# Will this change to a Trainium2 kernel pass its check?

The kernel runs 3 model parts in a row (pe, gru, lumina) on the 8 cores of one Trainium2 chip. It is written with Tile and Bass and kept as a source tree under src/, which a build step joins into one file. The check builds it, runs it in the instruction-level simulator with the race detector on, and compares the outputs with a reference. The source before the change passes.

## The change

~~~diff
--- a/src/lumina/mod.py
+++ b/src/lumina/mod.py
@@ -5,11 +5,10 @@
 def vector(k, which, c=0, count=1):
     at = KC * which + c
     return k.sb.l_mod[:, :, :].rearrange("p r j -> p (r j)")[:, at : at + count]
-def condition(k, batch, bank, free):
+def condition(k, batch, bank):
     nc, sb = k.nc, k.sb
     ps = sb.bank_bf(bank)[:, 0:KC]
     batch.done(k.pe)
-    k.pe.after(*free)
     k.act.after(k.pe, k.pe.mark(nc.tensor.transpose(ps, sb.v_cond[:, :], sb.k_ident[0:KC, 0:KC])))
     nc.scalar.copy(sb.l_c1[:, :], ps)
     k.pool.after(k.act, k.act.mark(nc.scalar.activation(out=sb.l_th[:, :], in_=ps, func=ACT.Tanh, scale=0.5)))
--- a/src/pe/attention.py
+++ b/src/pe/attention.py
@@ -5,8 +5,8 @@
 BANKS_NARROW, BANKS_WIDE, BANKS_FIRST = banks.of("max")[:1], banks.of("max")[1:2], banks.of("max_first")[::2]
 BANKS_SCORE, BANKS_OUT, BANKS_EARLY = banks.of("score"), banks.of("out"), banks.of("tile")[:2]
 JOBS = [(j, h) for j in range(len(CHUNKS)) for h in range(2)]
-WAIT, SPARE = 2, 11
-EARLY = 2
+WAIT, SPARE = -3, 11
+EARLY = 1
 LATER = (1, 3)
 class State:
     def __init__(self, k, p):
--- a/src/pe/first.py
+++ b/src/pe/first.py
@@ -52,7 +52,7 @@
         for part in project.product(self.k, self.p, n, which, line):
             part()
     def values(self, n, line):
-        project.turn_values(self.k, self.p, n, (self.k.pool, self.k.silu))
+        project.turn_values(self.k, self.p, n, (self.k.act, self.tables[2]))
         project.values(self.k, self.p, n, line)
     def spread(self, *which):
         sb, c = self.k.sb, CHUNKS[LOCAL]
@@ -77,7 +77,8 @@
         k.cols = vectors.turn(k, self.loads.late, project.BANK_SPARE)
     def condition(self):
         k = self.k
-        k.silu = mod.condition(k, self.loads.cond, project.BANK_SPARE, (k.act, max(self.tables.values())))
+        k.pe.after(k.dve, self.vector)
+        k.silu = mod.condition(k, self.loads.cond, project.BANKS_PRODUCT[V])
         tables.use(k, tables.ATTENTION)
 def run(k, loads):
     f = First(k, loads)
@@ -97,64 +98,66 @@
     f.send(1, k.act)
     f.sums(2, 0, 1)
     f.root(2)
-    f.bias()
+    f.condition()
     f.scale(1)
     f.turn(1)
     f.keep(1)
     f.scale(2)
     f.turn(2)
     f.keep(2)
+    f.bias()
     f.gain()
     f.blank(2)
     f.spread()
     warm(k, project.BANK_SPARE, 3)
+    f.table()
+    f.spread(0)
     f.ready(0)
     f.product(0, K)
-    f.table()
-    f.spread(0)
     f.product(0, Q)
     f.angled(0, K)
+    f.table(0)
     f.product(0, V, k.dve)
     f.angled(0, Q)
-    f.table(0)
     f.spread(1)
+    f.blank(3, 4, 5, 6, 7)
     f.summed(0, K, k.act)
     f.summed(0, Q, k.dve)
     f.table(1)
-    f.condition()
-    f.blank(3, 4, 5, 6, 7)
     f.ready(1)
     f.product(1, K)
     f.product(1, Q)
     f.angled(1, K)
     f.summed(1, K, k.act)
     f.angled(1, Q)
+    f.product(1, V, k.dve)
     f.summed(1, Q, k.dve)
     f.blank(8, 9)
     consts.load_minus(k, loads.minus)
     vectors.load_late(k, loads.late)
-    s = attention.begin(k, f.p, f.n)
-    for part in project.product(k, f.p, 1, V, parts=4):
-        s.early(k, 1)
-        part()
     f.ready(2)
     f.product(2, K)
-    s.early(k, 1)
+    p = f.p
+    calls = lambda which, bank, free: project.product(k, p, 2, which, None, 4, bank, free)
+    part = calls(Q, project.BANKS_PRODUCT[V], lambda: p.raw[1, V])
+    s = attention.begin(k, p, f.n)
+    for i in range(2):
+        s.early(k, 1)
+        part[i]()
     f.angled(2, K)
+    part[2]()
+    part[3]()
     f.summed(2, K, k.act)
     loads.minus.done(k.pe)
-    s.early(k, 3)
+    s.early(k, 2)
     f.values(0, k.act)
     f.values(1, k.act)
-    p = f.p
     def queries():
         f.angled(2, Q)
         k.pe.after(*p.values[2])
         f.summed(2, Q, k.dve, project.BANK_SPARE)
-    calls = lambda which, bank, free: project.product(k, p, 2, which, None, 4, bank, free)
-    none = lambda: None
-    p.beside = (*calls(Q, project.BANKS_PRODUCT[V], lambda: p.raw[1, V]), none)
-    p.late = (*calls(V, project.BANK_SPARE, lambda: p.values[1]), lambda: f.values(2, k.act), queries)
+    p.beside = (*calls(V, project.BANK_SPARE, lambda: p.values[1]), lambda: None)
+    p.late = (lambda: f.values(2, k.act), lambda: None, queries)
     p.vectors = f.vectors
     return p, s
 
--- a/src/pe/layer.py
+++ b/src/pe/layer.py
@@ -17,12 +17,9 @@
     loads = Loads(k)
     k.x.open(k.pool, k.sb.x_open)
     consts.load(k, loads.consts)
-    load.x_and_weights(k, loads.x, loads.qkv)
     vectors.load_early(k, loads.early)
     tables.use(k, tables.GATES)
-    loads.qkv.done(k.sp)
-    load.angles(k, loads.angles)
-    load.condition(k, loads.cond)
+    load.x_and_weights(k, loads)
     return loads
 def run(k):
     nc, sb = k.nc, k.sb
--- a/src/pe/load.py
+++ b/src/pe/load.py
@@ -5,15 +5,15 @@
     x = k.ins["pe_x"][:, :]
     by_slot, by_block = x.rearrange("(i c b) d -> c b i d", c=CORES, b=16), x.rearrange("(i c b) d -> c i b d", c=CORES, b=16)
     return [by_slot[c, :, 0:8] for c in range(CORES)], [by_block[c, 8:10] for c in range(CORES)]
-def x_and_weights(k, tiles, weights):
-    block = lambda t: tiles[t].load(k.nc.sync, k.sb.pe_x[:, t - 1], k.ins["pe_x"][(7 + t) * P : (8 + t) * P, :])
-    weight = lambda i, name: weights.load(k.nc.sync, k.sb.w_qkv[:, i], k.ins[name][:, :].rearrange("(p k) n -> p k n", k=8))
-    tiles[0].load_own(k.nc.sync, k.sb.pe_xo[:, 0], own_rows(k)[0])
-    block(1)
-    block(2)
-    weight(1, "pe_w_k")
-    weight(0, "pe_w_q")
-    weight(2, "pe_w_v")
+def x_and_weights(k, loads):
+    loads.x[0].load_own(k.nc.sync, k.sb.pe_xo[:, 0], own_rows(k)[0])
+    loads.x[0].done(k.sp)
+    for t in (1, 2):
+        loads.x[t].load(k.nc.sync, k.sb.pe_x[:, t - 1], k.ins["pe_x"][(7 + t) * P : (8 + t) * P, :])
+    angles(k, loads.angles)
+    loads.cond.load(k.nc.sync, k.sb.v_cond[:, :], vectors.rows_of(k.ins["lumina_cond"]))
+    for i, name in ((1, "pe_w_k"), (0, "pe_w_q"), (2, "pe_w_v")):
+        loads.qkv.load(k.nc.sync, k.sb.w_qkv[:, i], k.ins[name][:, :].rearrange("(p k) n -> p k n", k=8))
 def last_rows(k, batch):
     batch.load_own(k.nc.sync, k.sb.pe_xo[0:32, 1], own_rows(k)[1])
 def angles(k, batch):
@@ -21,8 +21,6 @@
         src = k.ins[name][:, :]
         batch.load(k.nc.sync, k.sb.pe_angn2[:, i], src[1024:1280].rearrange("(t p) d -> p t d", p=P))
         batch.load(k.nc.sync, k.sb.pe_angn[:, i].rearrange("p t d -> p (t d)"), src[0:1024].rearrange("(p t) d -> p (t d)", t=8))
-def condition(k, batch):
-    batch.load(k.nc.sync, k.sb.v_cond[:, :], vectors.rows_of(k.ins["lumina_cond"]))
 def output_weights(k):
     src = k.ins["pe_w_o"][:, :].rearrange("(k p) n -> p k n", p=128)
     return [(f"w_o{i}", k.sb.w_o[:, 4 * i : 4 * i + 4], src[:, 4 * i : 4 * i + 4]) for i in range(2)]
~~~

## Review

The diff reorders the calls of run in src/pe/first.py, moves condition ahead of bias and drops the wait on the tables from mod.condition. Which lines of First define table, scale, turn, bias, gain, condition, spread and vector?

~~~text
$ cat -n src/pe/first.py | sed -n '1,80p'
1	from src.common import banks, consts, rope, tables, vectors
2	from src.common.warm import warm
3	from src.lumina import mod
4	from src.pe import attention, norm, project
5	from src.pe.config import CHUNKS, GATHERED, LOCAL, ORDER, by_block
6	from src.pe.project import K, Q, V
7	IDLE = (4, 1, 1)
8	BANKS_TILE = banks.of("tile")
9	def blank(k, i):
10	    sb, j, h = k.sb, i // 2 % 2, i % 2
11	    cols = slice(640 * j, 640 * j + 640)
12	    part, value = ((sb.pe_qa[64:128, h, cols], 0.0), (sb.pe_ka[64:128, h, cols], 1.0), (sb.pe_va[:, 5 * h : 5 * h + 5, 64:192], 1.0))[i // 4]
13	    k.pool.after(k.pool, k.pool.n)
14	    return k.pool.chain(k.nc.gpsimd.memset(part, value))
15	def gathered(table, cols):
16	    src, out = cols.rearrange("p (t i c h) -> p i c h t", t=8, i=8, c=8), []
17	    for i in GATHERED:
18	        first, blocks, at, n, _, _ = CHUNKS[i]
19	        dst = table[:, at : at + n].rearrange("p (c i h t) -> p i c h t", c=8, i=blocks, t=8)
20	        out.append((dst, src[:, first : first + blocks]))
21	    return out
22	class First:
23	    def __init__(self, k, loads):
24	        self.k, self.loads, self.n, self.p = k, loads, norm.Norm(), project.Chunks()
25	        self.angles, self.fold, self.make, self.tables = rope.Tables(k.sb.pe_angx, project.BANK_SPARE), project.Fold(), {}, {}
26	    def sums(self, t, *halves):
27	        norm.sums(self.k, self.n, t, self.loads.x[t], halves)
28	    def root(self, t):
29	        norm.root(self.k, self.n, t)
30	    def blank(self, *parts):
31	        for i in parts:
32	            self.p.blank = blank(self.k, i)
33	    def scale(self, t):
34	        norm.scale(self.k, self.n, t)
35	    def turn(self, t):
36	        norm.turn(self.k, self.n, t, BANKS_TILE[t], project.BANK_SPARE, IDLE[t])
37	    def send(self, i, line):
38	        norm.send(self.k, self.n, i, BANKS_TILE[norm.OWN], line)
39	    def keep(self, t):
40	        norm.keep(self.k, self.n, t, BANKS_TILE[t])
41	    def early(self):
42	        self.vector = vectors.turn_early(self.k, self.loads.early, project.BANKS_PRODUCT[V])
43	    def bias(self):
44	        project.fold_bias(self.k, self.fold, self.loads.qkv, self.vector)
45	    def gain(self):
46	        project.fold_gain(self.k, self.fold, self.vector)
47	    def ready(self, n):
48	        for pair in self.fold.scaled:
49	            self.k.pe.after(*pair)
50	        norm.ready(self.k, self.n, self.k.pe, ORDER[n])
51	    def product(self, n, which, line=None):
52	        for part in project.product(self.k, self.p, n, which, line):
53	            part()
54	    def values(self, n, line):
55	        project.turn_values(self.k, self.p, n, (self.k.pool, self.k.silu))
56	        project.values(self.k, self.p, n, line)
57	    def spread(self, *which):
58	        sb, c = self.k.sb, CHUNKS[LOCAL]
59	        tables = (sb.pe_cosT, sb.pe_sinT)
60	        self.loads.angles.done(self.k.pool)
61	        if which:
62	            jobs = [(sb.pe_angn[:, a], lambda cols, a=a: gathered(tables[a], cols)) for a in which]
63	        else:
64	            jobs = [(sb.pe_angn2[:, a], lambda cols, a=a: [(by_block(tables[a], c), cols.rearrange("p (i c b) -> p i c b", c=8, b=16))]) for a in range(2)]
65	        self.make[which] = self.angles.spread(self.k, jobs)
66	    def table(self, *which):
67	        mark = self.make[which]()
68	        for n in (1, 2) if which else (0,):
69	            self.tables[n] = mark
70	    def angled(self, n, which):
71	        project.angled(self.k, self.p, n, self.tables[n], which)
72	    def summed(self, n, which, line, bank=None):
73	        project.summed(self.k, self.p, n, which, line, bank)
74	    def vectors(self):
75	        k = self.k
76	        self.p.turns[2, Q].hold(k.pe)
77	        k.cols = vectors.turn(k, self.loads.late, project.BANK_SPARE)
78	    def condition(self):
79	        k = self.k
80	        k.silu = mod.condition(k, self.loads.cond, project.BANK_SPARE, (k.act, max(self.tables.values())))
~~~

Lines 66 to 69 and 79 to 80 show tables holding ACT marks of the bank wait that the diff drops; line 36 gives BANK_SPARE to turn, line 42 gives BANKS_PRODUCT[V] to early, line 55 gives turn_values a wait that the diff alters. Which banks are these, and which waits do turn_values, product and fold_bias in src/pe/project.py set?

~~~text
$ cat -n src/pe/project.py | sed -n '1,80p'
1	from src.common import banks, rope
2	from src.common.names import ACT, P
3	from src.pe import norm
4	from src.pe.config import CHUNKS, KC, ORDER
5	Q, K, V = range(3)
6	BANKS_PRODUCT, BANKS_TURN, BANK_SPARE = [banks.of(n) for n in ("q", "k", "v")], banks.of("pair"), banks.of("spare")
7	BY_ACT = (0, 1)
8	class Fold:
9	    scaled, columns = (), 0
10	def fold_bias(k, f, weights, early):
11	    nc, sb = k.nc, k.sb
12	    weights.done(k.pe)
13	    k.pe.after(k.dve, early)
14	    ps = sb.bank(BANKS_PRODUCT[Q])
15	    for i in range(3):
16	        for c in range(KC):
17	            nc.tensor.matmul(ps[:, i : i + 1], lhsT=sb.w_qkv[:, i, c], rhs=sb.v_ba[:, c : c + 1], start=(c == 0), stop=False)
18	        inst = nc.tensor.matmul(ps[:, i : i + 1], lhsT=sb.v_bqkv[:, i], rhs=sb.k_ones[0:1, 0:1], start=False, stop=True)
19	    f.columns = k.pe.mark(inst)
20	def fold_gain(k, f, early):
21	    nc, sb = k.nc, k.sb
22	    for line in (k.act, k.dve):
23	        line.after(k.pe, f.columns)
24	        line.after(k.dve, early)
25	    nc.vector.tensor_copy(sb.v_cqk[:, :], sb.bank(BANKS_PRODUCT[Q])[:, 0:3])
26	    for c in range(KC):
27	        w, gain = sb.w_qkv[:, :, c], sb.v_gaf[:, c : c + 1]
28	        if c in BY_ACT:
29	            by_act = nc.scalar.activation(out=w, in_=w, func=ACT.Copy, scale=gain)
30	        else:
31	            by_dve = nc.vector.tensor_scalar_mul(w, w, gain)
32	    f.scaled = (k.act, k.act.mark(by_act)), (k.dve, k.dve.mark(by_dve))
33	class Chunks:
34	    def __init__(self):
35	        self.raw, self.read, self.turns, self.turned, self.values = {}, {}, {}, {}, {}
36	def raw(k, n, which):
37	    cols = CHUNKS[ORDER[n]][3]
38	    return (k.sb.pe_vb[:, n % 2] if which == V else k.sb.pe_qb[:, n % 2, which])[:, 0:cols]
39	def product(k, s, n, which, line=None, parts=1, bank=None, free=None):
40	    nc, sb, i, each = k.nc, k.sb, ORDER[n], KC // parts
41	    ps = sb.bank(BANKS_PRODUCT[which] if bank is None else bank)[:, 0 : CHUNKS[i][3]]
42	    def part(first):
43	        if n and not first:
44	            k.pe.after(*(free() if free else s.raw[n - 1, which]))
45	        for c in range(first, first + each):
46	            inst = nc.tensor.matmul(ps, lhsT=sb.w_qkv[:, which, c], rhs=norm.columns(k, i, c), start=(c == 0), stop=(c == KC - 1))
47	        if first + each == KC:
48	            out(inst)
49	    def out(inst):
50	        copier, dst, bias = line or k.act, raw(k, n, which), sb.v_cqk[:, which : which + 1]
51	        copier.after(k.pe, k.pe.mark(inst))
52	        copier.after(*s.read.get((n - 2, which), (k.act, 0)))
53	        if copier is k.act:
54	            inst = nc.scalar.activation(out=dst, in_=ps, func=ACT.Identity, bias=bias, scale=1.0)
55	        else:
56	            inst = nc.vector.tensor_scalar_add(dst, ps, bias)
57	        s.raw[n, which] = copier, copier.mark(inst)
58	    return [lambda at=at: part(at) for at in range(0, KC, each)]
59	def angled(k, s, n, tables, which):
60	    sb = k.sb
61	    _, _, t0, cols, _, _ = CHUNKS[ORDER[n]]
62	    before = s.turns.get((n - 1, which))
63	    k.dve.after(k.act, tables)
64	    s.read[n, which] = k.dve, rope.products(
65	        k, raw(k, n, which), s.raw[n, which], sb.pe_cosT[:, t0 : t0 + cols], sb.pe_sinT[:, t0 : t0 + cols],
66	        sb.pe_t1[:, which, 0:cols], sb.pe_t2[:, which, 0:cols], before.turned if before else None,
67	    )
68	def summed(k, s, n, which, line, bank=None):
69	    sb = k.sb
70	    _, _, t0, cols, _, _ = CHUNKS[ORDER[n]]
71	    dst, before = (sb.pe_qa, sb.pe_ka)[which], s.turns.get((n - 1, which))
72	    if before:
73	        before.hold(k.pe)
74	    outs = [(slice(64 * h, 64 * h + 64), dst[0:64, h, t0 : t0 + cols], line) for h in range(2)]
75	    bank = BANKS_TURN[which] if bank is None else bank
76	    s.turns[n, which] = rope.add(k, s.read[n, which][1], bank, cols, sb.pe_t1[:, which, 0:cols], sb.pe_t2[:, which, 0:cols], outs)
77	def turn_values(k, s, n, free):
78	    _, _, _, cols, _, _ = CHUNKS[ORDER[n]]
79	    ps = k.sb.bank_bf(BANK_SPARE)[:, 0:cols]
80	    k.pe.after(*free)
~~~

The lines of First name norm.sums, norm.turn, norm.keep and norm.scale, and line 36 passes IDLE, whose entries 4, 1, 1 stand in line 7. Which lines of src/pe/norm.py wait for the x loads, and on which bank and engine do turn and its warm-up run?

~~~text
$ cat -n src/pe/norm.py | sed -n '1,80p'
1	from src.common import consts
2	from src.common.names import ALU, CORES, P
3	from src.common.warm import warm
4	from src.pe.config import CHUNKS, EPS, GATHERED, KC, LOCAL
5	OWN, LAST = 0, (1, 2)
6	class Norm:
7	    def __init__(self):
8	        self.sums, self.stats, self.roots, self.rows, self.turned, self.copied = {}, {}, {}, {}, {}, {}
9	def rows_of(k, t):
10	    return k.sb.pe_x[:, t - 1] if t else k.sb.pe_xo[:, 0]
11	def sums(k, s, t, x_batch, halves):
12	    x_batch.done(k.dve)
13	    for half in halves:
14	        s.sums[t] = k.dve.mark(k.nc.vector.bn_stats(k.sb.v_st[:, t, half], rows_of(k, t)[:, 512 * half : 512 * half + 512]))
15	def root(k, s, t):
16	    nc, sb, rs = k.nc, k.sb, k.sb.v_rs[:, t : t + 1]
17	    k.dve.after(k.dve, s.sums[t])
18	    s.stats[t] = k.dve.mark(nc.vector.bn_aggr(sb.v_mv[:, t], sb.v_st[:, t].rearrange("p a b -> p (a b)")))
19	    k.pool.after(k.dve, s.stats[t])
20	    k.pool.chain(nc.gpsimd.tensor_scalar_add(rs, sb.v_mv[:, t, 1:2], EPS))
21	    s.roots[t] = k.pool.mark(consts.inverse_root(k, rs, 1))
22	def scale(k, s, t):
23	    nc, sb = k.nc, k.sb
24	    k.dve.after(k.pool, s.roots[t])
25	    k.dve.after(k.dve, s.stats[t])
26	    s.rows[t] = k.dve.mark(
27	        nc.vector.tensor_scalar(out=sb.pe_hn[:, t], in0=rows_of(k, t), scalar1=sb.v_mv[:, t, 0:1], scalar2=sb.v_rs[:, t : t + 1], op0=ALU.subtract, op1=ALU.mult)
28	    )
29	def turned_rows(k, bank):
30	    return k.sb.bank_bf(bank).rearrange("p (k t) -> p k t", k=KC)
31	def turn(k, s, t, bank, spare, idle):
32	    ps = turned_rows(k, bank)
33	    warm(k, spare, idle)
34	    k.pe.after(k.dve, s.rows[t])
35	    for c in range(KC):
36	        inst = k.nc.tensor.transpose(ps[:, c], k.sb.pe_hn[:, t, c:1024:KC], k.sb.k_ident[:, :])
37	    s.turned[t] = k.pe.mark(inst)
38	def send(k, s, i, bank, line):
39	    nc, sb = k.nc, k.sb
40	    line.after(k.pe, s.turned[OWN])
41	    if i:
42	        line.after(*s.copied[OWN, i - 1])
43	    copy = nc.scalar.copy if line is k.act else nc.vector.tensor_copy
44	    first, blocks = CHUNKS[i][:2]
45	    src = turned_rows(k, bank).rearrange("p k (b i) -> p k i b", i=8)[:, :, first : first + blocks]
46	    s.copied[OWN, i] = line, line.mark(copy(sb.pe_hs[:, i].rearrange("p k (i b) -> p k i b", b=16), src))
47	    k.pool.after(*s.copied[OWN, i])
48	    k.x.gather(f"h{i}", inputs(k, i).rearrange("p r k t -> p r (k t)"), sb.pe_hs[:, i].rearrange("p k t -> p (k t)"))
49	def keep(k, s, t, bank):
50	    _, blocks, _, _, _, _ = CHUNKS[LOCAL]
51	    dst = k.sb.pe_hT2[:, :, :].rearrange("p k (c i b) -> p k i c b", c=CORES, i=blocks)[:, :, t - LAST[0]]
52	    k.act.after(k.pe, s.turned[t])
53	    s.copied[t] = k.act, k.act.mark(k.nc.scalar.copy(dst, turned_rows(k, bank).rearrange("p k (c b) -> p k c b", b=16)))
54	def inputs(k, i):
55	    return (k.sb.pe_hT0, k.sb.pe_hT1)[i][:, :, :, :]
56	def columns(k, i, c):
57	    return inputs(k, i)[:, :, c] if i in GATHERED else k.sb.pe_hT2[:, c]
58	def ready(k, s, line, i):
59	    if i in GATHERED:
60	        k.x.arrived(line, f"h{i}")
61	    for t in () if i in GATHERED else LAST:
62	        line.after(*s.copied[t])
~~~

Lines 43 and 44 of project.py give product at n of 0 no wait on its bank, so condition's ACT reads of BANKS_PRODUCT[V] need another guard; line 14 of project.py puts bias on the Q bank. Hazards: bank sharing, lost spare wait, lost silu wait, SP blocking, late Q and V order. Who uses silu, BANK_SPARE and banks.of?

~~~text
$ grep -rnE 'silu|banks\.of|def of|def warm|"spare"|def turn_early|def turn\b|BANK_SPARE|\.beside|\.late\b|WAIT\b|EARLY\b|SPARE\b' src
src/main.py:19:        self.gains = self.x2_moved = self.silu = self.blank = 0
src/pe/first.py:8:BANKS_TILE = banks.of("tile")
src/pe/first.py:25:        self.angles, self.fold, self.make, self.tables = rope.Tables(k.sb.pe_angx, project.BANK_SPARE), project.Fold(), {}, {}
src/pe/first.py:35:    def turn(self, t):
src/pe/first.py:36:        norm.turn(self.k, self.n, t, BANKS_TILE[t], project.BANK_SPARE, IDLE[t])
src/pe/first.py:55:        project.turn_values(self.k, self.p, n, (self.k.pool, self.k.silu))
src/pe/first.py:77:        k.cols = vectors.turn(k, self.loads.late, project.BANK_SPARE)
src/pe/first.py:80:        k.silu = mod.condition(k, self.loads.cond, project.BANK_SPARE, (k.act, max(self.tables.values())))
src/pe/first.py:89:    warm(k, project.BANK_SPARE, 3)
src/pe/first.py:110:    warm(k, project.BANK_SPARE, 3)
src/pe/first.py:135:    vectors.load_late(k, loads.late)
src/pe/first.py:153:        f.summed(2, Q, k.dve, project.BANK_SPARE)
src/pe/first.py:156:    p.beside = (*calls(Q, project.BANKS_PRODUCT[V], lambda: p.raw[1, V]), none)
src/pe/first.py:157:    p.late = (*calls(V, project.BANK_SPARE, lambda: p.values[1]), lambda: f.values(2, k.act), queries)
src/pe/norm.py:31:def turn(k, s, t, bank, spare, idle):
src/pe/output.py:4:BANKS, BANK_B, BANKS_OWN, BANKS_NORM, BANKS_NORM_B = (banks.of(name) for name in ("wo", "wo_b", "own", "norm", "norm_b"))
src/pe/layer.py:13:        self.early, self.late, self.consts, self.minus, self.qkv = (Batch(tc, n) for n in ("early", "late", "consts", "minus", "qkv"))
src/pe/layer.py:49:            k.mod = mod.columns(k, k.silu, (j,))
src/pe/layer.py:59:    h2 = output.run(k, own.mark, lambda count: warm(k, banks.of("warm_wo"), count))
src/pe/mlp.py:6:BANKS, BANKS_DOWN, BANK_LAST = banks.of("up"), banks.of("down"), banks.of("down_last")
src/pe/mlp.py:63:    def turn(self, chunks):
src/pe/project.py:6:BANKS_PRODUCT, BANKS_TURN, BANK_SPARE = [banks.of(n) for n in ("q", "k", "v")], banks.of("pair"), banks.of("spare")
src/pe/project.py:79:    ps = k.sb.bank_bf(BANK_SPARE)[:, 0:cols]
src/pe/project.py:90:    src = k.sb.bank_bf(BANK_SPARE)[:, 0:cols].rearrange("p (t h e) -> p t h e", h=2, e=64)
src/pe/attention.py:5:BANKS_NARROW, BANKS_WIDE, BANKS_FIRST = banks.of("max")[:1], banks.of("max")[1:2], banks.of("max_first")[::2]
src/pe/attention.py:6:BANKS_SCORE, BANKS_OUT, BANKS_EARLY = banks.of("score"), banks.of("out"), banks.of("tile")[:2]
src/pe/attention.py:8:WAIT, SPARE = 2, 11
src/pe/attention.py:9:EARLY = 2
src/pe/attention.py:15:        self.score_ring, self.early_ring = softmax.Pass(BANKS_SCORE), softmax.Pass(BANKS_EARLY)
src/pe/attention.py:19:            first, second, finish = max_units(k, self, job, i < EARLY)
src/pe/attention.py:20:            self.first += first if i < EARLY else []
src/pe/attention.py:21:            units = second if i < EARLY else [unit for pair in zip(first, second) for unit in pair]
src/pe/attention.py:102:    for call in p.beside:
src/pe/attention.py:110:        if i < len(p.late):
src/pe/attention.py:111:            p.late[i]()
src/pe/attention.py:112:        if i == len(p.late):
src/pe/attention.py:115:        while maxes and len(maxes) > beside - (i + 1 - WAIT) * beside / (len(units) - SPARE - WAIT):
src/gru/layer.py:24:    g, late = entry.g, output.Output(k, 2, 1, banks.of("late"))
src/gru/layer.py:27:        warm(k, banks.of("warm_gru"), 2)
src/gru/layer.py:37:        self.k, self.g, self.part = k, g, output.Output(k, 0, 2, (banks.of("early"),))
(77 lines in all)
~~~

Lines 102 to 115 of src/pe/attention.py show where beside and late calls run and where WAIT sets the pace; WAIT of -3 acts at line 115, EARLY of 1 at lines 19 to 21. In what order do the early units run?

~~~text
$ cat -n src/pe/attention.py | sed -n '1,80p'
1	from src.common import banks, softmax
2	from src.common.names import AXIS, P
3	from src.pe.config import CHUNKS, ORDER, SCALE, TILES
4	PIECES = ((0, 512), (512, 768))
5	BANKS_NARROW, BANKS_WIDE, BANKS_FIRST = banks.of("max")[:1], banks.of("max")[1:2], banks.of("max_first")[::2]
6	BANKS_SCORE, BANKS_OUT, BANKS_EARLY = banks.of("score"), banks.of("out"), banks.of("tile")[:2]
7	JOBS = [(j, h) for j in range(len(CHUNKS)) for h in range(2)]
8	WAIT, SPARE = 2, 11
9	EARLY = 2
10	LATER = (1, 3)
11	class State:
12	    def __init__(self, k, p):
13	        self.p = p
14	        self.narrow, self.wide, self.wide_first = (softmax.Pass(slots) for slots in (BANKS_NARROW, BANKS_WIDE, BANKS_FIRST))
15	        self.score_ring, self.early_ring = softmax.Pass(BANKS_SCORE), softmax.Pass(BANKS_EARLY)
16	        self.rows, self.scored, self.weighed, self.inverse, self.divided = {}, {}, {}, {}, {}
17	        self.first, self.maxes, row = [], [], None
18	        for i, job in enumerate(JOBS):
19	            first, second, finish = max_units(k, self, job, i < EARLY)
20	            self.first += first if i < EARLY else []
21	            units = second if i < EARLY else [unit for pair in zip(first, second) for unit in pair]
22	            at = 0 if i == 1 else 2
23	            self.maxes += [*units[:at], *([row] if row else []), *units[at:]]
24	            row = finish
25	        self.maxes += [lambda: None, row]
26	    def early(self, k, count):
27	        for _ in range(count):
28	            self.first.pop(0)()
29	def max_units(k, s, job, early):
30	    sb, nc = k.sb, k.nc
31	    j, h = job
32	    _, _, t0, n, _, _ = CHUNKS[j]
33	    tiles = n // P
34	    m, marks = sb.pe_m1[:, h, 0:tiles], []
35	    def unit(t, i):
36	        k0, width = PIECES[i]
37	        if (t, i) == (0, 0):
38	            s.p.turns[ORDER.index(j), 0].hold(k.pe)
39	        ring = ((s.early_ring if early else s.narrow), (s.wide if s.score_ring.count else s.wide_first))[i]
40	        softmax.max_unit(k, ring, sb.pe_qa[:, h, t0 + t * P : t0 + (t + 1) * P], sb.pe_ka[:, h], k0, width, sb.pe_m2[:, h, t, i : i + 1])
41	        if (t, i) == (tiles - 1, 1):
42	            k.dve.after(*ring.read[ring.count - 1])
43	            marks.append(k.dve.mark(nc.vector.reduce_max(out=m, in_=sb.pe_m2[:, h, 0:tiles], axis=AXIS.X)))
44	    def finish():
45	        s.rows[job] = k.act, softmax.max_rows(k, m, marks[0], tiles, s.narrow, sb.pe_qa[64:65, h, t0 : t0 + n], k.act)
46	    return [lambda t=t: unit(t, 0) for t in range(tiles)], [lambda t=t: unit(t, 1) for t in range(tiles)], finish
47	def units_of(job):
48	    tiles = 512 // CHUNKS[job[0]][3]
49	    return [(job, t, tiles) for t in range(0, TILES, tiles)]
50	def score(k, s, job, t, tiles):
51	    sb, (j, h) = k.sb, job
52	    _, _, t0, n, _, _ = CHUNKS[j]
53	    probs = (sb.pe_PT0, sb.pe_PT1)[h]
54	    if t == 0:
55	        k.pe.after(*s.rows[job])
56	    free = (k.pe, s.weighed.get((j - 1, h, t + tiles - 1)))
57	    keys = [sb.pe_ka[:, h, u * P : (u + 1) * P] for u in range(t, t + tiles)]
58	    s.scored[job, t] = softmax.score_unit(k, s.score_ring, sb.pe_qa[:, h, t0 : t0 + n], keys, n, SCALE, probs[:, t : t + tiles, 0:n], free)
59	def value(k, s, job, t, tiles):
60	    sb, (j, h) = k.sb, job
61	    n = CHUNKS[j][3]
62	    probs = (sb.pe_PT0, sb.pe_PT1)[h]
63	    if t == 0:
64	        k.pe.after(k.dve, s.divided.get((j - 1, h)))
65	    for u in range(t, t + tiles):
66	        s.weighed[j, h, u] = softmax.value_unit(k, sb.bank(BANKS_OUT[h])[:, 0:n], sb.pe_va[:, u, h * P : h * P + P], probs[:, u, 0:n], s.scored[job, t], u == 0, u == TILES - 1)
67	def invert(k, s, job):
68	    sb, (j, h) = k.sb, job
69	    n = CHUNKS[j][3]
70	    mine, sums = softmax.halves(h == 1)
71	    k.act.after(k.pe, s.weighed[j, h, TILES - 1])
72	    k.act.after(k.dve, s.divided.get((j - 1, h)))
73	    k.act.chain(softmax.log(k, sb.pe_ln[mine, 0:n], sb.bank(BANKS_OUT[h])[sums, 0:n]))
74	    s.inverse[job] = k.act.mark(softmax.inverse(k, sb.pe_rl[mine, 0:n], sb.pe_ln[mine, 0:n]))
75	def divide(k, s, job):
76	    sb, (j, h) = k.sb, job
77	    _, _, _, n, each, own = CHUNKS[j]
78	    mine = softmax.halves(h == 1)[0]
79	    src = sb.bank(BANKS_OUT[h])[mine, 0:n].rearrange("p (c w) -> p c w", w=each)
80	    rec = sb.pe_rl[mine, 0:n].rearrange("p (c w) -> p c w", w=each)
~~~

Lines 18 to 24 with EARLY of 1 send the second job's narrow units to the narrow ring of line 39, and line 22 still sets the first job's row ahead of the second job's units. Lines 102 to 115, printed by the grep only in part, hold the order of beside, late and maxes. Which calls does the loop run, and does it start scores before their banks are free?

~~~text
$ cat -n src/pe/attention.py | sed -n '80,140p'
80	    rec = sb.pe_rl[mine, 0:n].rearrange("p (c w) -> p c w", w=each)
81	    k.dve.after(k.act, s.inverse[job])
82	    s.divided[job] = k.dve.mark(k.nc.vector.tensor_mul(sb.pe_mix[mine, :, own : own + each], src, rec))
83	    if h == 1:
84	        k.pool.after(k.dve, s.divided[job])
85	        k.x.scatter(f"mix{j}", sb.pe_mixall[:, :, own : own + each], sb.pe_mix[:, :, own : own + each])
86	def begin(k, p, n):
87	    for which in range(2):
88	        p.turns[1, which].hold(k.pe)
89	    k.pe.after(k.pool, p.blank)
90	    for pair in n.copied.values():
91	        k.pe.after(*pair)
92	    return State(k, p)
93	def run(k, p, s, behind_projections, after_maxes):
94	    for n in (0, 2):
95	        p.turns[n, 1].hold(k.pe)
96	    for n, which in ((1, 0), (2, 1)):
97	        k.pe.after(*p.raw[n, which])
98	    k.pe.after(*s.early_ring.read[s.early_ring.count - 1])
99	    maxes = s.maxes
100	    units = [unit for job in JOBS for unit in units_of(job)]
101	    later, last = {}, []
102	    for call in p.beside:
103	        maxes.pop(0)()
104	        call()
105	    k.pe.after(*s.wide_first.read[s.wide_first.count - 1])
106	    beside = len(maxes)
107	    for i in range(len(units) + 2 + LATER[-1]):
108	        if i < len(units):
109	            score(k, s, *units[i])
110	        if i < len(p.late):
111	            p.late[i]()
112	        if i == len(p.late):
113	            p.vectors()
114	            behind_projections()
115	        while maxes and len(maxes) > beside - (i + 1 - WAIT) * beside / (len(units) - SPARE - WAIT):
116	            maxes.pop(0)()
117	            if not maxes:
118	                last = after_maxes()
119	        if last:
120	            last.pop(0)()
121	        if 2 <= i < len(units) + 2:
122	            job, t, tiles = units[i - 2]
123	            k.pe.after(*p.values[(1, 1, 1, 1, 2, 2, 2, 2, 0, 0)[t]])
124	            value(k, s, job, t, tiles)
125	            if t + tiles == TILES:
126	                later[i + LATER[0]] = lambda job=job: invert(k, s, job)
127	                later[i + LATER[1]] = lambda job=job: divide(k, s, job)
128	        if i in later:
129	            later[i]()
130	    return s
~~~

Lines 102 to 111 run beside calls with one max each and each late call after the score of the same step; lines 94 to 98 wait for raw[1, 0], raw[2, 1] and the early ring, and nothing there names raw[2, Q]. first.py imports banks from src/common. Which bank numbers have tile, q, k, v, pair, spare, max, max_first, score and out?

~~~text
$ grep -rnE '^' src/common/banks.py
1:from src.common.stages import STAGES
2:ROWS = (
3:    ("tile", (0, 1, 4), "start", "qkv", ()),
4:    ("q", (2,), "start", "qkv", ()),
5:    ("k", (3,), "start", "qkv", ()),
6:    ("pair", (4, 5), "start", "qkv", ("tile",)),
7:    ("v", (6,), "start", "qkv", ()),
8:    ("spare", (7,), "start", "qkv", ()),
9:    ("max", (0, 1, 2), "att", "att", ()),
10:    ("max_first", (1, 2, 3, 4), "att", "att", ("max",)),
11:    ("score", (3, 4, 5), "att", "att", ("max_first",)),
12:    ("out", (6, 7), "att", "att", ()),
13:    ("own", (1, 2), "att", "att", ("max", "max_first")),
14:    ("mod", (0,), "att", "att", ("max",)),
15:    ("wo", (0, 1, 2, 3), "wo", "wo", ()),
16:    ("norm_b", (0, 1), "wo", "wo", ("wo",)),
17:    ("wo_b", (6,), "wo", "wo", ()),
18:    ("norm", (4, 5), "wo", "wo", ()),
19:    ("warm_wo", (3,), "wo", "wo", ("wo",)),
20:    ("up", (0, 1, 2, 3, 6, 7, 4, 5), "up", "up", ()),
21:    ("down", (0, 1, 2, 3), "down", "down", ()),
22:    ("rows0", (4, 7), "gru_out", "gru_out", ()),
23:    ("gate_rx", (0, 1), "gru", "gru", ()),
24:    ("gate_z", (2, 3), "gru", "gru", ()),
25:    ("gate_h", (4,), "gru", "gru", ()),
26:    ("state", (5, 6), "down", "gru", ()),
27:    ("warm_gru", (7,), "gru", "gru", ()),
28:    ("shift", (7, 3), "gru", "gru", ("gate_z", "warm_gru")),
29:    ("angles", (1,), "gru", "gru", ("gate_rx",)),
30:    ("late", (1, 3), "gru", "gru_out", ("gate_rx", "gate_z", "shift", "angles")),
31:    ("norm_x", (0, 2), "gru_out", "l_in", ()),
32:    ("rows1_late", (5,), "gru_out", "l_in", ()),
33:    ("down_last", (5,), "l_in", "l_in", ("rows1_late",)),
34:    ("warm_in", (3,), "l_in", "l_in", ()),
35:    ("pack", (0, 1, 2), "l_qkv", "l_qkv", ()),
36:    ("mean", (3, 4), "l_qkv", "l_qkv", ()),
37:    ("rows0_last", (5,), "l_qkv", "l_qkv", ()),
38:    ("l_v", (6, 7), "l_qkv", "l_qkv", ()),
39:    ("l_score", (0, 1, 2), "l_att", "l_att", ()),
40:    ("l_max", (3, 4, 5), "l_att", "l_att", ()),
(67 lines in all)
~~~

The rows give v bank 6, spare 7, tile 0, 1, 4, q 2, k 3, max 0, 1, 2, max_first from 1 to 4, score 3, 4, 5 and out 6, 7, so condition leaves 7 for 6, which early used. The diff trusts self.vector, the DVE mark from vectors.turn_early: which queue issues load_early?

~~~text
$ grep -rnE '^' src/common/vectors.py
1:from src.common.names import BF, F32, P
2:LIST = (
3:    ("pe_b_o", 8), ("pe_ls_a", 8), ("pe_g_m", 8), ("pe_b_m", 8), ("pe_b_down", 8), ("pe_ls_m", 8), ("pe_b_up", 32),
4:    ("lumina_b_mod", 9),
5:)
6:HEADS = (("lumina_gq", "lumina_g_qn", "lumina_g_qn"), ("lumina_gk", "lumina_g_kn", "lumina_g_kn"), ("lumina_gqk", "lumina_g_qn", "lumina_g_kn"))
7:COL, _n = {}, 0
8:for _name, _rows in LIST:
9:    COL[_name] = (_n, _rows)
10:    _n += _rows
11:for _name, _a, _b in HEADS:
12:    COL[_name] = (_n, 1)
13:    _n += 1
14:N_ALL = _n
15:ROWS = (
16:    ("v_rows", 1792, (P, P), BF, "start", "att"),
17:    ("v_cols", 2048, (P, P), F32, "start", "end"),
18:    ("v_bols", 2560, (P, 8), F32, "start", "end"),
19:    ("v_bdls", 2592, (P, 8), F32, "start", "end"),
20:    ("v_ba", 2624, (P, 8), BF, "start", "end"),
21:    ("v_gaf", 1568, (P, 8), F32, "start", "end"),
22:    ("v_cqk", 2656, (P, 3), F32, "start", "end"),
23:    ("v_st", 1600, (P, 3, 2, 6), F32, "start", "end"),
24:    ("v_mv", 1760, (P, 3, 2), F32, "start", "end"),
25:    ("v_rs", 3840, (P, 3), F32, "start", "end"),
26:)
27:def col(k, name, i=0, count=1):
28:    at, rows = COL[name]
29:    assert i + count <= rows
30:    return k.sb.v_cols[:, at + i : at + i + count]
31:def rows_of(ap):
32:    flat = ap[:, :].flatten() if len(ap.shape) == 2 else ap[:]
33:    return flat.rearrange("(r p) -> r p", p=P)
34:def load_early(k, batch):
35:    sb, ins, engine = k.sb, k.ins, k.nc.scalar
36:    row = lambda name: ins[name][:].rearrange("(r p) -> r p", r=1)
37:    for i, name in enumerate(("pe_g_a", "pe_b_a")):
38:        batch.load(engine, sb.v_gb[:, i], row(name))
39:    for i, name in enumerate(("pe_b_q", "pe_b_k", "pe_b_v")):
40:        batch.load(engine, sb.v_bqkv[:, i], row(name))
(66 lines in all)
~~~

Lines 34 to 40 put load_early on the scalar queue; turn_early is cut off, so the mark is not shown. The diff drops loads.qkv.done(k.sp) in src/pe/layer.py and holds SP at loads.x[0] in src/pe/load.py. What is Loads made of here, and what stands next on SP?

~~~text
$ cat -n src/pe/layer.py | sed -n '1,65p'
1	from src.common import banks, consts, tables, vectors
2	from src.common.lines import Batch
3	from src.common.warm import warm
4	from src.gru import layer as gru_layer
5	from src.lumina import layer as lumina_layer
6	from src.lumina import load as lumina_load
7	from src.lumina import mod
8	from src.pe import attention, first, load, mlp, output
9	from src.pe.config import GATHERED
10	class Loads:
11	    def __init__(self, k):
12	        tc = k.tc
13	        self.early, self.late, self.consts, self.minus, self.qkv = (Batch(tc, n) for n in ("early", "late", "consts", "minus", "qkv"))
14	        self.angles, self.cond, self.own = (Batch(tc, n) for n in ("angles", "cond", "own"))
15	        self.x = [Batch(tc, f"x{t}") for t in range(3)]
16	def start(k):
17	    loads = Loads(k)
18	    k.x.open(k.pool, k.sb.x_open)
19	    consts.load(k, loads.consts)
20	    load.x_and_weights(k, loads.x, loads.qkv)
21	    vectors.load_early(k, loads.early)
22	    tables.use(k, tables.GATES)
23	    loads.qkv.done(k.sp)
24	    load.angles(k, loads.angles)
25	    load.condition(k, loads.cond)
26	    return loads
27	def run(k):
28	    nc, sb = k.nc, k.sb
29	    loads = start(k)
30	    up, (down, down_tail, down_last) = load.up_weights(k), load.down_weights(k)
31	    projected, s = first.run(k, loads)
32	    for key in ("open", *(f"h{i}" for i in GATHERED)):
33	        k.x.arrived(k.sp, key)
34	    k.sp.after(k.pool, k.blank)
35	    load.last_rows(k, loads.own)
36	    for key, out, in_ in (*lumina_load.mod_weights(k), *load.output_weights(k), *up, *down_last):
37	        k.stream.push(key, out, in_)
38	    own, sent = [], k.x.so_far()
39	    def behind_projections():
40	        k.x.departed(k.pool, sent)
41	        k.sp.after(k.pool, k.pool.mark(nc.gpsimd.nop()))
42	        marks = [*projected.read.values(), *((k.pe, turn.turned) for turn in projected.turns.values())]
43	        for key, out, in_ in down:
44	            k.stream.push(key, out, in_, marks)
45	    def after_maxes():
46	        own.append(output.Own(k, loads.own, s.wide.read[s.wide.count - 1]))
47	        def column(j):
48	            k.pe.after(*s.narrow.read[s.narrow.count - 1])
49	            k.mod = mod.columns(k, k.silu, (j,))
50	        calls = [*(lambda j=j: column(j) for j in range(9)), lambda: own.append(mod.keep(k, k.mod))]
51	        for i, call in enumerate(own[0].calls()):
52	            calls.insert(2 * i, call)
53	        return calls
54	    attention.run(k, projected, s, behind_projections, after_maxes)
55	    own, read = own
56	    k.pe.after(k.dve, read)
57	    k.x.arrived(k.sp, "mix2")
58	    k.stream.each(down_tail, 4, 1, [(k.pe, k.mod)])
59	    h2 = output.run(k, own.mark, lambda count: warm(k, banks.of("warm_wo"), count))
60	    tables.use(k, tables.GELU)
61	    mod.send(k, read, h2)
62	    act, x2_mark = mlp.up(k, h2)
63	    tables.use(k, tables.GATES)
64	    for line in (k.act, k.dve):
65	        k.x.departed(line, k.x.so_far())
~~~

Loads makes one Batch from src/common/lines.py per group of loads; SP goes on to "open", h0 and h1, line 34's k.blank and unmarked weight pushes at lines 36 and 37. The diff loads angles and v_cond sooner and runs condition sooner. Where do these tiles and the pushed weights lie, for which stages, and who sets k.blank?

~~~text
$ grep -rnE 'k\.blank|"(v_cond|v_gb|v_bqkv|l_c1|l_th|l_mod|l_silu|pe_ang[a-z0-9]*|pe_xo?|pe_hn|pe_hs|pe_hT[012]|pe_q[ab]|pe_[kv]a|pe_vb|pe_t[12]|pe_cosT|pe_m[12]|x_open|w_[a-z0-9_]+|l_w[a-z0-9_]*)", ?\(?[0-9A-Z]' src
src/pe/first.py:85:    k.blank = k.pool.chain(k.nc.gpsimd.memset(k.sb.pe_xo[:, 1], 0.0))
src/pe/layer.py:34:    k.sp.after(k.pool, k.blank)
src/pe/plan.py:6:    ("w_qkv", W_QKV, (P, 3, 8, P), BF, "start", "qkv"),
src/pe/plan.py:7:    ("w_o", W_O, (P, 8, 1024), BF, "start", "wo"),
src/pe/plan.py:8:    ("w_up", W_UP, (P, 8, 8, 512), BF, "start", "up"),
src/pe/plan.py:9:    ("w_dn_last", W_DN, (P, 32, P), BF, "start", "l_in"),
src/pe/plan.py:10:    ("w_dn", DN_HEAD_AT, (P, DN_HEAD, DN_COLS), BF, "att", "down"),
src/pe/plan.py:11:    ("w_dn_tail", DN_TAIL_AT, (P, 32 - DN_HEAD, DN_COLS), BF, "up", "down"),
src/pe/plan.py:12:    ("pe_xo", DN_TAIL_AT, (P, 2, 1024), BF, "start", "att"),
src/pe/plan.py:13:    ("pe_hn", DN_HEAD_AT, (P, 3, 1024), BF, "start", "qkv"),
src/pe/plan.py:14:    ("pe_x", DN_HEAD_AT + 6144, (P, 2, 1024), BF, "start", "qkv"),
src/pe/plan.py:15:    ("pe_t2", DN_HEAD_AT + 10240, (P, 2, 512), BF, "start", "qkv"),
src/pe/plan.py:16:    ("pe_angx", DN_HEAD_AT + 12288, (P, 8, 2, 32, 2), BF, "start", "qkv"),
src/pe/plan.py:17:    ("pe_vb", DN_HEAD_AT + 14336, (P, 2, 512), BF, "start", "qkv"),
src/pe/plan.py:18:    ("pe_hs", DN_HEAD_AT + 16384, (P, 2, 8, 64), BF, "start", "qkv"),
src/pe/plan.py:19:    ("pe_hT0", A0, (P, 8, 8, 64), BF, "start", "qkv"),
src/pe/plan.py:20:    ("pe_hT1", A0 + 8192, (P, 8, 8, 64), BF, "start", "qkv"),
src/pe/plan.py:21:    ("pe_hT2", A0 + 16384, (P, 8, 256), BF, "start", "qkv"),
src/pe/plan.py:22:    ("pe_qb", A0 + 20736, (P, 2, 2, 512), BF, "start", "qkv"),
src/pe/plan.py:23:    ("pe_t1", A0 + 27136, (P, 2, 512), BF, "start", "qkv"),
src/pe/plan.py:24:    ("pe_qa", A0 + 29184, (P, 2, 1280), BF, "start", "att"),
src/pe/plan.py:25:    ("pe_ka", A0 + 34304, (P, 2, 1280), BF, "start", "att"),
src/pe/plan.py:26:    ("pe_va", A0 + 39424, (P, 10, 256), BF, "start", "att"),
src/pe/plan.py:27:    ("v_gb", A0 + 44544, (1, 2, 1024), BF, "start", "start"),
src/pe/plan.py:28:    ("pe_cosT", A0 + 44544, (P, 1280), BF, "qkv", "qkv"),
src/pe/plan.py:31:    ("v_bqkv", A0 + 53504, (1, 3, P), BF, "start", "qkv"),
src/pe/plan.py:32:    ("v_cond", A0 + 54272, (12, P), BF, "start", "qkv"),
src/pe/plan.py:33:    ("pe_angn", A0 + 52224, (P, 2, 8, 32), BF, "start", "qkv"),
src/pe/plan.py:34:    ("pe_angn2", A0 + 53248, (P, 2, 2, 32), BF, "start", "qkv"),
src/pe/plan.py:37:    ("pe_m2", A0 + 20480, (P, 2, 4, 2), F32, "att", "att"),
src/pe/plan.py:38:    ("pe_m1", A0 + 20608, (P, 2, 4), BF, "att", "att"),
src/common/consts.py:10:    ("x_open", 4032, (1, 9, 2), BF, "start", "end"),
src/lumina/plan.py:7:    ("l_w_qkv", W0, (P, 12, 576), BF, "down", "l_qkv"),
src/lumina/plan.py:8:    ("l_w_o", W0 + 13824, (P, 2, 1536), BF, "down", "l_wo"),
src/lumina/plan.py:9:    ("l_w_mod", DN_TAIL_AT + 4096, (P, 12, 1152), BF, "start", "wo"),
src/lumina/plan.py:10:    ("l_w_gate", W0 + 47616, (P, 12, 512), BF, "gru", "l_ff"),
src/lumina/plan.py:11:    ("l_w_up", W0 + 59904, (P, 12, 512), BF, "gru", "l_ff"),
src/lumina/plan.py:12:    ("l_w_down", W0 + 72192, (P, 4, 1536), BF, "gru", "l_down"),
src/lumina/plan.py:13:    ("l_silu", 3264, (P, 12), BF, "start", "wo"),
src/lumina/plan.py:15:    ("l_mod", 3360, (P, 8, 9), F32, "start", "end"),
(42 lines in all)
~~~

src/pe/plan.py puts v_gb and pe_cosT both at A0 + 44544, v_gb for start, pe_cosT for qkv; angn, angn2, v_bqkv and v_cond begin at 52224, 53248, 53504 and 54272 and do not overlap. k.blank is set at first.py:85. How do load, load_own and done of Batch count, so that SP and DVE may both wait on x[0]?

~~~text
$ cat -n src/common/lines.py | sed -n '1,80p'
1	from src.common.cores import arms
2	class Line:
3	    def __init__(self, tc, engine, name):
4	        self.e, self.name = engine, name
5	        self.sem = tc.alloc_semaphore(f"line_{name}")
6	        self.n = 0
7	        self.seen = {}
8	    def mark(self, inst):
9	        inst.then_inc(self.sem, 1)
10	        self.n += 1
11	        return self.n
12	    def chain(self, inst):
13	        value = self.mark(inst)
14	        self.after(self, value)
15	        return value
16	    def after(self, line, value):
17	        if value and self.seen.get(line.name, 0) < value:
18	            self.e.wait_ge(line.sem, value)
19	            self.seen[line.name] = value
20	class Batch:
21	    def __init__(self, tc, name):
22	        self.name, self.sem, self.n = name, tc.alloc_semaphore(f"batch_{name}"), 0
23	    def load(self, engine, out, in_):
24	        engine.dma_start(out=out, in_=in_).then_inc(self.sem, 16)
25	        self.n += 16
26	        return self
27	    def load_own(self, engine, out, by_rank):
28	        for _, rank in arms(engine):
29	            engine.dma_start(out=out, in_=by_rank[rank]).then_inc(self.sem, 16)
30	        self.n += 16
31	    def done(self, line):
32	        if line.seen.get(self.name, 0) < self.n:
33	            line.e.wait_ge(self.sem, self.n)
34	            line.seen[self.name] = self.n
~~~

Lines 23 to 34 let each engine keep its own seen value and wait at the batch's present total, so SP and DVE may both wait on x[0]; nothing clears it. Still open: bank 7 between table(), table(0), table(1) and turn_values. In src/common/rope.py, named by first.py:1 and 25, what does Tables wait for, and who reads its bank?

~~~text
$ cat -n src/common/rope.py | sed -n '1,70p'
1	from src.common.names import P
2	class Tables:
3	    def __init__(self, wide, bank):
4	        self.wide, self.bank, self.turned, self.copied = wide, bank, 0, 0
5	    def spread(self, k, jobs):
6	        nc, at = k.nc, 0
7	        k.pool.after(k.pe, self.turned)
8	        for angles, _ in jobs:
9	            n = angles.shape[1]
10	            src = angles.unsqueeze(3).broadcast_to([P, n, 32, 2])
11	            for half in range(2):
12	                spread = k.pool.mark(nc.gpsimd.tensor_copy(self.wide[:, at : at + n, half], src))
13	            at += n
14	        return lambda: self.turn(k, jobs, spread)
15	    def turn(self, k, jobs, spread):
16	        nc, sb, at = k.nc, k.sb, 0
17	        k.pe.after(k.pool, spread)
18	        k.pe.after(k.act, self.copied)
19	        ps, todo = sb.bank_bf(self.bank), []
20	        for angles, copies in jobs:
21	            n = angles.shape[1]
22	            for t in range(at, at + n):
23	                src = self.wide[:, t].rearrange("p h i two -> p (h i two)")
24	                inst = nc.tensor.transpose(ps[:, t * P : (t + 1) * P], src, sb.k_ident[:, :])
25	            todo += copies(ps[:, at * P : (at + n) * P])
26	            at += n
27	        self.turned = k.pe.mark(inst)
28	        k.act.after(k.pe, self.turned)
29	        for dst, src in todo:
30	            self.copied = k.act.mark(nc.scalar.copy(dst, src))
31	        return self.copied
32	class Turn:
33	    def __init__(self, raw, turned, read):
34	        self.raw, self.turned, self.read = raw, turned, read
35	    def hold(self, line):
36	        for pair in self.read:
37	            line.after(*pair)
38	def products(k, raw, raw_mark, cos, sin, t1, t2, free):
39	    k.dve.after(*raw_mark)
40	    k.dve.after(k.pe, free)
41	    k.nc.vector.tensor_mul(t1, raw, cos)
42	    return k.dve.mark(k.nc.vector.tensor_mul(t2, raw, sin))
43	def add(k, mark, bank, n, t1, t2, outs):
44	    nc, sb = k.nc, k.sb
45	    ps = sb.bank(bank)[:, 0:n]
46	    k.pe.after(k.dve, mark)
47	    nc.tensor.matmul(ps, lhsT=sb.k_ident[:, :], rhs=t1, start=True, stop=False)
48	    turned = k.pe.mark(nc.tensor.matmul(ps, lhsT=sb.k_turn[:, :], rhs=t2, start=False, stop=True))
49	    read = []
50	    for rows, dst, line in outs:
51	        line.after(k.pe, turned)
52	        read.append((line, line.mark((nc.scalar.copy if line is k.act else nc.vector.tensor_copy)(dst, ps[rows]))))
53	    return Turn(mark, turned, read)
~~~

Lines 18, 28 and 31 of rope.py close bank 7: each turn waits for the previous ACT copies, and table(1) stores the last copy's mark in tables[1] and tables[2]. The lines did not show turn_early's bank reads, the rows of l_c1 and l_th, or the rest of mod.condition; these stay open. Does the changed kernel pass with them?

## Verdict

1. The change moves condition from bank 7 to bank 6, reorders loads and products, and starts the maxes of run's score loop sooner. 2. Bank 6: the new wait on self.vector likely covers early's readers. The ACT reads in condition precede fold_gain's ACT mark (project.py:28, 32); ready waits for it (first.py:48) before product(0, V). Warm-ups in turn stay on bank 7 (norm.py:33). 3. Bank 7: silu guarded turn_values before. Now tables[2], table(1)'s last ACT copy (rope.py:18, 28-31), does. The V product waits for values[1]; queries waits for values[2]. 4. Bank 6, (2, Q): free waits for raw[1, V]; value likely follows ACT's score mark, after raw[2, Q] on ACT. 5. pe_angx: spread waits for turned (rope.py:7), and each spread still follows the table before it. 6. SP: Batch waits are never-cleared totals in lines.py:20-34; x[0] needs no later SP load. v_cond and the angle tiles do not overlap (plan.py:31-34). 7. Pace: 38 maxes remain after beside. Row 1 is the 11th and runs at i = 8, before its score at i = 10. turns[2, Q] is set at i = 2, before the 9th max at i = 5. The maxes end at i = 37. 8. Heaviest risk: condition on bank 6; its shown guards hold. Open but judged unlikely to fail: turn_early's reads, l_c1 and l_th placement, condition's tail.

Forecast: passes.

## The check

~~~text
tile_stack_pe_gru_lumina.py: 48 modules, 2307 lines
Relative error of output 0 in the simulator: 2.944e-03
Relative error of output 1 in the simulator: 4.073e-03
Relative error of output 2 in the simulator: 4.555e-03
1 passed
~~~

## What the pass rests on

The kernel passed, so the guards held. The heaviest point is the bank that condition takes, since norm.py:33 issues a warm-up on bank 7 just after it. From that line and first.py:2: which bytes of its bank does warm write, and does it wait for anything first?

~~~text
$ grep -rnE '^' src/common/warm.py
1:def warm(k, bank, count):
2:    rhs = k.sb.k_mats[:, :, :].rearrange("p a b -> p (a b)")
3:    for _ in range(count):
4:        k.nc.tensor.matmul(k.sb.bank(bank), lhsT=k.sb.k_ident[:, :], rhs=rhs, start=True, stop=True)
~~~

Line 33 of norm.py calls warm ahead of its wait on rows. The changed src/pe/first.py now holds condition before scale(1). Which calls stand on PE between the condition transpose and the warm-up of turn(1), and on which line does the bank argument stand?

~~~text
$ cat -n src/pe/first.py | sed -n '74,125p'
74	    def vectors(self):
75	        k = self.k
76	        self.p.turns[2, Q].hold(k.pe)
77	        k.cols = vectors.turn(k, self.loads.late, project.BANK_SPARE)
78	    def condition(self):
79	        k = self.k
80	        k.pe.after(k.dve, self.vector)
81	        k.silu = mod.condition(k, self.loads.cond, project.BANKS_PRODUCT[V])
82	        tables.use(k, tables.ATTENTION)
83	def run(k, loads):
84	    f = First(k, loads)
85	    loads.consts.done(k.pe)
86	    k.blank = k.pool.chain(k.nc.gpsimd.memset(k.sb.pe_xo[:, 1], 0.0))
87	    f.blank(0, 1)
88	    f.sums(0, 0, 1)
89	    f.root(0)
90	    warm(k, project.BANK_SPARE, 3)
91	    f.early()
92	    f.sums(1, 0)
93	    f.scale(0)
94	    f.turn(0)
95	    f.send(0, k.act)
96	    f.sums(1, 1)
97	    f.root(1)
98	    f.send(1, k.act)
99	    f.sums(2, 0, 1)
100	    f.root(2)
101	    f.condition()
102	    f.scale(1)
103	    f.turn(1)
104	    f.keep(1)
105	    f.scale(2)
106	    f.turn(2)
107	    f.keep(2)
108	    f.bias()
109	    f.gain()
110	    f.blank(2)
111	    f.spread()
112	    warm(k, project.BANK_SPARE, 3)
113	    f.table()
114	    f.spread(0)
115	    f.ready(0)
116	    f.product(0, K)
117	    f.product(0, Q)
118	    f.angled(0, K)
119	    f.table(0)
120	    f.product(0, V, k.dve)
121	    f.angled(0, Q)
122	    f.spread(1)
123	    f.blank(3, 4, 5, 6, 7)
124	    f.summed(0, K, k.act)
125	    f.summed(0, Q, k.dve)
~~~

The diff shows that condition reads its bank twice on ACT, once by copy and once by Tanh. In src/lumina/mod.py, what does the rest of condition do, and does PE wait for those reads there?

~~~text
$ cat -n src/lumina/mod.py | sed -n '1,30p'
1	from src.common import banks, vectors
2	from src.common.names import ACT, P
3	from src.lumina.config import GAIN_A, GAIN_M, KC, SHIFT_A
4	BANK = banks.of("mod")
5	def vector(k, which, c=0, count=1):
6	    at = KC * which + c
7	    return k.sb.l_mod[:, :, :].rearrange("p r j -> p (r j)")[:, at : at + count]
8	def condition(k, batch, bank):
9	    nc, sb = k.nc, k.sb
10	    ps = sb.bank_bf(bank)[:, 0:KC]
11	    batch.done(k.pe)
12	    k.act.after(k.pe, k.pe.mark(nc.tensor.transpose(ps, sb.v_cond[:, :], sb.k_ident[0:KC, 0:KC])))
13	    nc.scalar.copy(sb.l_c1[:, :], ps)
14	    k.pool.after(k.act, k.act.mark(nc.scalar.activation(out=sb.l_th[:, :], in_=ps, func=ACT.Tanh, scale=0.5)))
15	    k.pool.chain(nc.gpsimd.tensor_mul(sb.l_c0[:, :], sb.l_th[:, :], sb.l_c1[:, :]))
16	    k.pool.chain(nc.gpsimd.tensor_add(sb.l_c0[:, :], sb.l_c0[:, :], sb.l_c1[:, :]))
17	    return k.pool.chain(nc.gpsimd.tensor_scalar_mul(sb.l_silu[:, :], sb.l_c0[:, :], 0.5))
18	def chunk(k, j, silu):
19	    nc, sb = k.nc, k.sb
20	    k.pe.after(k.pool, silu)
21	    for i in range(3):
22	        k.stream.wait(k.pe, f"l_mod{i}")
23	    for c in range(KC):
24	        inst = nc.tensor.matmul(sb.bank(BANK)[:, j : j + 1], lhsT=sb.l_w_mod[:, c, j * P : (j + 1) * P], rhs=sb.l_silu[:, c : c + 1], start=(c == 0), stop=(c == KC - 1))
25	    return inst
26	def columns(k, silu, blocks):
27	    for j in blocks:
28	        inst = chunk(k, j, silu)
29	    return k.pe.mark(inst)
30	def keep(k, mark):
~~~

Lines 1 to 4 of warm.py write a full bank and wait for nothing; lines 101 to 103 of first.py put turn(1)'s warm-up next on PE after condition's transpose, and condition in mod.py sets no wait on PE for the ACT reads. Does the kernel still pass if condition goes back to bank 7?

The choice of bank 6 for condition keeps its transposed columns out of the reach of PE's warm-ups on bank 7. In mod.py lines 13 and 14 ACT reads those columns by a copy and by Tanh. With BANK_SPARE, PE issues turn(1)'s warm-up (norm.py:33) right after the transpose, with no wait for ACT in between, and the matmul of warm.py:4 overwrites the whole of bank 7, so PE's write and ACT's two reads should be unordered.

~~~diff
--- a/src/pe/first.py
+++ b/src/pe/first.py
@@ -78,7 +78,7 @@
     def condition(self):
         k = self.k
         k.pe.after(k.dve, self.vector)
-        k.silu = mod.condition(k, self.loads.cond, project.BANKS_PRODUCT[V])
+        k.silu = mod.condition(k, self.loads.cond, project.BANK_SPARE)
         tables.use(k, tables.ATTENTION)
 def run(k, loads):
     f = First(k, loads)
~~~

Data race: the race detector should report RaceCondition in bank 7 between turn(1)'s warm-up matmul on PE and the reads of condition on ACT at mod.py lines 13 and 14.

~~~text
tile_stack_pe_gru_lumina.py: 48 modules, 2307 lines
E   concourse.bass_interp.WorkerRaceCondition: Worker process crashed during simulation: 1 (exit code 1), 2 (exit code 1), 3 (exit code 1), 4 (exit code 1), 5 (exit code 1), 6 (exit code 1), 7 (exit code 1), 8 (exit code 1)
E   Worker 1 raised bass_rust.PsumBankConflict: PSUM bank conflict (core 0): Activation READ(psum_banks) and the earlier PE WRITE(psum_banks) both use PSUM bank 7, partitions 0-31, and nothing orders them: the earlier instruction is PE instruction #33 and engine Activation is only synchronized with PE instructions through #32. Two engines may not access one 2048-byte PSUM bank within the same 32-partition quadrant at the same time, reads included and whether or not their bytes overlap (here partitions 0-127 on PE and 0-127 on Activation): the bank is one single-ported RAM per partition and the hardware does not arbitrate. On trn2 the NEFF runs to completion and NRT reports TRAINIUM_NC_ERROR_TYPE_PSUM_COLLISION (NRT_EXEC_COMPLETED_WITH_ERR, code 1004), a colliding read can return corrupted data and a colliding Activation or DVE write is mostly dropped; measured for every pairing of a PE write, an Activation read or write and a DVE read or write in one block, clean across quadrants and across banks. Order the two with a semaphore wait, or put them on different banks. (neuron-cc's sched
E   Prior Instruction I-623 :  PE Matmult out=[dt.float32@psum_banks_set+3584:[[4096, 128], [1, 512]]] in=[dt.bfloat16@timed_kernel/k_mats_94_set:[[512, 128], [1, 512]], dt.bfloat16@timed_kernel/k_mats_94_set:[[512, 128], [1, 128]]] start_tensor_calc=True stop_tensor_calc=True tile_size=(128, 128) tile_position=(0, 0)  layer=timed_kernel
E   Current Instruction I-611 : ACT TensorCopy wait:S[line_pe]>=3 out=[dt.float32@timed_kernel/l_c1_190_set:[[12, 128], [1, 12]]] in=[dt.bfloat16@psum_banks_set+7168:[[8192, 128], [1, 12]]]  layer=timed_kernel
E   Prior WRITE AP: PhysicalAccessPattern(ap=[[4096, 128], [1, 512]], offset=3584, dtype=dt.float32, dynamic_ap_info=None, memref='psum_banks', memsetref='psum_banks_set', shape_register=None, bass_ap=None)
E   Current READ AP: PhysicalAccessPattern(ap=[[8192, 128], [1, 12]], offset=7168, dtype=dt.bfloat16, dynamic_ap_info=None, memref='psum_banks', memsetref='psum_banks_set', shape_register=None, bass_ap=None)
E   Prior Instruction Traceback:
E     File "test_sim_stack_pe_gru_lumina.py", line 1161, in test_tile_stack_pe_gru_lumina
E       _rtest()
E     File "test_sim_stack_pe_gru_lumina.py", line 867, in test_tile_stack_pe_gru_lumina
E       _ret = tile_stack_pe_gru_lumina_kernel(tc, ins, outs)
E     File "src/main.py:35, in tile_stack_pe_gru_lumina_kernel
E       schedule__run(k)
E     File "src/schedule.py:15, in schedule__run
E       schedule__stages(k)
E     File "src/schedule.py:21, in schedule__stages
E       y, last_product, entry, angles = pe_layer__run(k)
E     File "src/pe/layer.py:28, in pe_layer__run
E       projected, s = pe_first__run(k, loads)
E     File "src/pe/first.py:103, in pe_first__run
E       f.turn(1)
E     File "src/pe/first.py:36, in turn
E       pe_norm__turn(self.k, self.n, t, pe_first__BANKS_TILE[t], pe_project__BANK_SPARE, pe_first__IDLE[t])
E     File "src/pe/norm.py:33, in pe_norm__turn
E       common_warm__warm(k, spare, idle)
E     File "src/common/warm.py:4, in common_warm__warm
E       k.nc.tensor.matmul(k.sb.bank(bank), lhsT=k.sb.k_ident[:, :], rhs=rhs, start=True, stop=True)
E   Current Instruction Traceback:
E     File "test_sim_stack_pe_gru_lumina.py", line 1161, in test_tile_stack_pe_gru_lumina
E       _rtest()
E     File "test_sim_stack_pe_gru_lumina.py", line 867, in test_tile_stack_pe_gru_lumina
E       _ret = tile_stack_pe_gru_lumina_kernel(tc, ins, outs)
E     File "src/main.py:35, in tile_stack_pe_gru_lumina_kernel
E       schedule__run(k)
E     File "src/schedule.py:15, in schedule__run
E       schedule__stages(k)
E     File "src/schedule.py:21, in schedule__stages
E       y, last_product, entry, angles = pe_layer__run(k)
E     File "src/pe/layer.py:28, in pe_layer__run
E       projected, s = pe_first__run(k, loads)
...
E       k.silu = lumina_mod__condition(k, self.loads.cond, pe_project__BANK_SPARE)
E     File "src/lumina/mod.py:13, in lumina_mod__condition
E       nc.scalar.copy(sb.l_c1[:, :], ps)
E   (The other workers' errors are in this exception's `raised`, and on stderr.)
1 failed
~~~

## Why

In the changed src/pe/first.py, condition runs before turn(1), whose warm-up (norm.py:33) writes bank 7 with no wait for ACT; condition takes bank 6. PE next writes bank 6 in product(0, V). Before that, table() makes PE wait for Pool work that follows condition's ACT reads (rope.py:17, mod.py:14), and ready(0) waits for fold_gain's later ACT mark (project.py:32). This version passed; with only the bank changed to 7, worker 1 raised PsumBankConflict between warm.py:4 and mod.py:13. The pair bears out the bank choice but isolates neither of those waits nor the other new orders.

In these versions, condition's bank held where PE, before writing it again, waited for ACT or Pool work behind ACT's reads, and failed where an unguarded warm-up wrote it first.

Read before the verdict: src/pe/first.py:1-80, src/pe/project.py:1-80, src/pe/norm.py:1-80, src/pe/attention.py:1-80, src/pe/attention.py:80-140, src/pe/layer.py:1-65, src/common/lines.py:1-80, src/common/rope.py:1-70.
